# Will this change to a Trainium2 kernel pass its check?

The kernel runs 3 model parts in a row (unet, rnnt, qwen05) on the 8 cores of one Trainium2 chip. It is written with Tile and Bass and kept as a source tree under src/, which a build step joins into one file. The check builds it, runs it in the instruction-level simulator with the race detector on, and compares the outputs with a reference. The source before the change passes.

## The change

~~~diff
--- a/src/common/groupnorm.py
+++ b/src/common/groupnorm.py
@@ -5,30 +5,27 @@
 def stats(k, s, parts, t, first=0):
     for i, part in enumerate(parts):
         s.dve.up(k.nc.vector.bn_stats(out=t.stats[:, first + i, :], in_=part))
-def run(k, s, parts, h, outs, t, gain, bias, func, bank, pending=None):
-    nc, v, w, dve = k.nc, k.nc.vector, t.w, s.dve
+def center(k, ps, x, start, stop):
+    return k.nc.tensor.matmul(ps[0:80, 0:1], lhsT=k.c.centers[:], rhs=x, start=start, stop=stop)
+def run(k, s, parts, h, outs, t, gain, bias, func, banks, pending=False):
+    nc, v, w, dve, (ps, ps2) = k.nc, k.nc.vector, t.w, s.dve, (k.arena.banks(n) for n in banks)
     def then(inst):
         dve.wait(dve, dve.up(inst))
-    mean, var, shifted, scale, shift, dev, spread, root = (w[:, i : i + 1] for i in range(8))
-    ps = k.arena.banks(bank)
+    mean, var, shifted, scale, shift, square, spread, root, steep = (w[:, i : i + 1] for i in range(9))
+    dev, spreads = ps[0:80, 0:1], ps2[0:80, 0:1]
     dve.own()
-    then(v.bn_aggr(out=w[:, 0:2], in_=t.stats[:, 0 : len(parts), :]))
-    if pending is not None:
-        then(v.tensor_add(mean, mean, pending))
-    s.pe.wait(dve, dve.n)
-    dve.wait(s.pe, s.pe.up(nc.tensor.matmul(ps[0:80, 0:1], lhsT=k.c.centers[:], rhs=mean, start=True, stop=True)))
-    then(v.tensor_copy(dev, ps[0:80, 0:1]))
-    s.pe.wait(dve, dve.up(v.scalar_tensor_tensor(out=var, in0=dev, scalar=dev, in1=var, op0=ALU.mult, op1=ALU.add)))
-    done = s.pe.up(nc.tensor.matmul(ps[0:80, 1:2], lhsT=k.c.groups[:], rhs=var, start=True, stop=True))
+    s.pe.wait(dve, dve.up(v.bn_aggr(out=w[:, 0:2], in_=t.stats[:, 0 : len(parts), :])))
+    dve.wait(s.pe, s.pe.up(center(k, ps, mean, start=not pending, stop=True)))
+    nc.tensor.matmul(spreads, lhsT=k.c.groups[:], rhs=var, start=True, stop=False)
+    s.pe.wait(dve, dve.up(v.tensor_scalar(out=square, in0=dev, scalar1=dev, scalar2=None, op0=ALU.mult)))
+    done = s.pe.up(nc.tensor.matmul(spreads, lhsT=k.c.groups[:], rhs=square, start=False, stop=True))
     then(v.tensor_sub(shifted, mean, dev))
-    if pending is not None:
-        then(v.tensor_sub(shifted, shifted, pending))
     dve.wait(s.pe, done)
-    s.pool.wait(dve, dve.up(v.tensor_scalar(out=spread, in0=ps[0:80, 1:2], scalar1=EPS, scalar2=None, op0=ALU.add)))
+    s.pool.wait(dve, dve.up(v.tensor_scalar(out=spread, in0=spreads, scalar1=EPS, scalar2=None, op0=ALU.add)))
+    then(v.tensor_mul(steep, shifted, gain))
     dve.wait(s.pool, roots.inverse(k, s, root, spread))
-    then(v.tensor_mul(scale, root, gain))
-    n = dve.up(v.scalar_tensor_tensor(out=shift, in0=shifted, scalar=scale, in1=bias, op0=ALU.mult, op1=ALU.subtract, reverse1=True))
-    s.act.wait(dve, n)
+    dve.up(v.scalar_tensor_tensor(out=shift, in0=steep, scalar=root, in1=bias, op0=ALU.mult, op1=ALU.subtract, reverse1=True))
+    s.act.wait(dve, dve.up(v.tensor_mul(scale, root, gain)))
     if func == mybir.ActivationFunctionType.Identity:
         dve.own()
         last = dve.up(v.tensor_scalar(out=outs.pop(), in0=parts[-1], scalar1=scale, scalar2=shift, op0=ALU.mult, op1=ALU.add))
--- a/src/unet/conv.py
+++ b/src/unet/conv.py
@@ -1,14 +1,17 @@
 from src.unet import config as cf
 def uses(w, h, pair):
     return dict(pe=[w, *h, pair])
-def emit(k, s, w, h, pair):
+def emit(k, s, w, h, pair, x=None):
+    if x is not None:
+        for b in range(2):
+            k.nc.tensor.matmul(pair[0:80, b, 0 : cf.HALF], lhsT=k.c.ident[0:80, 0:80], rhs=x[:, b * cf.HALF : (b + 1) * cf.HALF], start=True, stop=False)
     parts = [(t, j, b) for t in range(cf.KT - 1) for j in (1, 0, 2) for b in range(2)] + [(cf.KT - 1, j, b) for b in range(2) for j in (1, 0, 2)]
     done = []
     for n, (t, j, b) in enumerate(parts):
         lo, hi = b * cf.HALF, b * cf.HALF + cf.HALF
         lo, hi = (max(lo, 1), hi) if j == 0 else (lo, min(hi, cf.T - 1)) if j == 2 else (lo, hi)
         out = pair[0:80, b, lo - b * cf.HALF : hi - b * cf.HALF]
-        mm = k.nc.tensor.matmul(out, lhsT=w[:, j, t, :], rhs=h[t][:, lo + j - 1 : hi + j - 1], start=n < 2, stop=(t, j) == (cf.KT - 1, 2))
+        mm = k.nc.tensor.matmul(out, lhsT=w[:, j, t, :], rhs=h[t][:, lo + j - 1 : hi + j - 1], start=n < 2 and x is None, stop=(t, j) == (cf.KT - 1, 2))
         if n == 0:
             k.stream.open(mm)
         if (t, j) == (cf.KT - 1, 2):
--- a/src/unet/norms.py
+++ b/src/unet/norms.py
@@ -6,8 +6,8 @@
 from src.common import turn
 from src.unet import config as cf
 from src.unet import conv
-ALU, ACTF = mybir.AluOpType, mybir.ActivationFunctionType
-BANK = 2
+ACTF = mybir.ActivationFunctionType
+BANKS = (2, 3)
 def halves(t):
     return [t[:, 0 : cf.HALF], t[:, cf.HALF : cf.T]]
 def banks(pair):
@@ -19,40 +19,40 @@
     if cf.FILL[n]:
         fill.run(k, k.arena.pairs[2], p.zeros, cf.FILL[n])
 def open_section(k, p, source, turned=()):
-    small = [*p.norm, *k.arena.over(BANK), k.c.groups, k.c.centers]
+    small = [*p.norm, *k.arena.over(*BANKS), k.c.groups, k.c.centers]
     return order.section(k, pe=[*small, *turned], dve=[*small, *source], pool=[p.w, k.c.neg_half], act=[p.w, *source])
-def convolved(k, p, source, w, h, pair):
-    return open_section(k, p, [pair, *source], conv.uses(w, h, pair)["pe"])
+def convolved(k, p, w, h, pair, n, x=None):
+    return open_section(k, p, [pair], [*conv.uses(w, h, pair)["pe"], p.pend[n], *([k.c.ident, x] if x else [])])
+def normed(k, s, p, w, h, pair, n, out, gain, bias, func, x=None):
+    groupnorm.center(k, k.arena.banks(BANKS[0]), p.pend[n][:], start=True, stop=False)
+    for b, done in enumerate(conv.emit(k, s, w, h, pair, x)):
+        s.dve.wait(s.pe, done)
+        groupnorm.stats(k, s, [banks(pair)[b]], p, b)
+    groupnorm.run(k, s, banks(pair), out, halves(out), p, p.col[gain], p.col[bias], func, BANKS, pending=True)
 def first(k, p):
     pair = k.arena.pairs[0]
     ps = turn.view(pair[:, 0, :], 80, cf.T)
-    with open_section(k, p, [pair, p.pend], [*p.rows, k.c.ident]) as s:
+    with open_section(k, p, [pair, *p.pend], [*p.rows, k.c.ident]) as s:
         groupnorm.stats(k, s, halves(ps), p)
-        s.dve.wait(s.dve, columns.to_columns(k, s, p.cols[:], [rows[:] for rows in p.rows], BANK))
-        s.dve.up(k.nc.vector.tensor_add(p.pend[:], p.col["b_c1c"], p.col["time"]))
-        groupnorm.run(k, s, halves(ps), p.h[0], halves(p.h[0]), p, p.col["g_r1"], p.col["b_r1"], ACTF.Silu, BANK)
+        s.dve.wait(s.dve, columns.to_columns(k, s, p.cols[:], [rows[:] for rows in p.rows], BANKS[0]))
+        s.dve.up(k.nc.vector.tensor_add(p.pend[0][:], p.col["b_c1c"], p.col["time"]))
+        s.dve.up(k.nc.vector.tensor_copy(p.pend[1][:], p.col["b_c2c"]))
+        s.dve.up(k.nc.vector.tensor_add(p.pend[2][:], p.col["b_c2c"], p.col["b_o"]))
+        groupnorm.run(k, s, halves(ps), p.h[0], halves(p.h[0]), p, p.col["g_r1"], p.col["b_r1"], ACTF.Silu, BANKS)
     send(k, p, 0)
     with order.section(k, dve=[pair, p.x]) as s:
         s.dve.up(k.nc.vector.tensor_copy(p.x[:], ps))
 def second(k, p, pair):
-    with convolved(k, p, [p.pend], p.w1, p.every[0], pair) as s:
-        for b, done in enumerate(conv.emit(k, s, p.w1, p.every[0], pair)):
-            s.dve.wait(s.pe, done)
-            groupnorm.stats(k, s, [banks(pair)[b]], p, b)
-        groupnorm.run(k, s, banks(pair), p.h[1], halves(p.h[1]), p, p.col["g_r2"], p.col["b_r2"], ACTF.Silu, BANK, pending=p.pend[:])
+    with convolved(k, p, p.w1, p.every[0], pair, 0) as s:
+        normed(k, s, p, p.w1, p.every[0], pair, 0, p.h[1], "g_r2", "b_r2", ACTF.Silu)
     send(k, p, 1)
 def third(k, p, pair, beside):
-    with convolved(k, p, [p.x, p.res], p.w2, p.every[1], pair) as s:
-        for b, done in enumerate(conv.emit(k, s, p.w2, p.every[1], pair)):
-            s.dve.wait(s.pe, done)
-            part = halves(p.x)[b]
-            s.dve.wait(s.dve, s.dve.up(k.nc.vector.scalar_tensor_tensor(
-                out=part, in0=banks(pair)[b], scalar=p.col["b_c2c"], in1=part, op0=ALU.add, op1=ALU.add)))
-            groupnorm.stats(k, s, [part], p, b)
-        groupnorm.run(k, s, halves(p.x), p.h[0], halves(p.h[0]), p, p.col["g_at"], p.col["b_at"], ACTF.Identity, BANK)
-        s.act.up(k.nc.scalar.activation(
-            out=p.res[:].rearrange("c r (n s) -> c n r s", s=16), in_=p.x[:].rearrange("c (n r s) -> c n r s", n=6, s=16),
-            func=ACTF.Identity, bias=p.col["b_o"], scale=1.0))
+    with convolved(k, p, p.w2, p.every[1], pair, 1, p.x) as s:
+        normed(k, s, p, p.w2, p.every[1], pair, 1, p.h[0], "g_at", "b_at", ACTF.Identity, p.x)
     send(k, p, 2, beside)
+    with order.section(k, act=[pair, p.res, p.pend[2]]) as s:
+        for b, part in enumerate(banks(pair)):
+            out = p.res[:].rearrange("c r (n s) -> c n r s", s=16)[:, 3 * b : 3 * b + 3, :, :]
+            s.act.up(k.nc.scalar.activation(out=out, in_=part.rearrange("c (n r s) -> c n r s", n=3, s=16), func=ACTF.Identity, bias=p.pend[2][:], scale=1.0))
     k.x.scatter([(cf.RESID, p.resid_d[:, :], p.res[:])], "R c S t -> S (R c) t")
 
--- a/src/unet/plan.py
+++ b/src/unet/plan.py
@@ -16,9 +16,9 @@
         self.rows = [put(f"u_rows{i}", [n, 80], BF16) for i, n in enumerate(cf.SPLIT)]
         self.qrows = put("u_qrows", [3, 128], BF16)
         self.cols, self.qcols = put("u_cols", [80, 10], F32), put("u_qcols", [128, 3], F32)
-        self.bq8, self.pend = put("u_bq8", [128, 2], F32), put("u_pend", [80, 1], F32)
-        self.stats, self.w = put("u_stats", [80, 2, 6], F32), put("u_w", [80, 8], F32)
-        self.x = put("u_x", [80, 768], F32)
+        self.bq8, self.pend = put("u_bq8", [128, 2], F32), [put(f"u_pend{i}", [80, 1], F32) for i in range(3)]
+        self.stats, self.w = put("u_stats", [80, 2, 6], F32), put("u_w", [80, 16], F32)
+        self.x = put("u_x", [80, 768], BF16)
         self.h = [put("u_h0", [80, 768], BF16), second]
         gathers = (put, k.arena.region("unet gathers"))
         self.every = [[place(f"u_every{n}{t}", [128, 768], BF16) for t in range(5)] for n, place in enumerate(gathers)]
~~~

## Review

The diff makes groupnorm.run take two banks, (2, 3), where norms.py passed bank 2 alone, and seeds PSUM with centers and ident matmuls. Which lines of src/ call groupnorm, place PSUM banks or pairs, or name the centers, ident and pend tiles?

~~~text
$ grep -rnE 'groupnorm\.|arena\.(banks|over|pairs)|def (banks|over|pairs|section)|c\.(centers|groups|ident|neg_half)|centers|\.pend\b|norms\.|conv\.emit' src
src/qwen05/down.py:8:        k, h, psum = self.k, self.h, [self.k.arena.pairs[n] for n in PAIRS]
src/qwen05/down.py:15:            ps = k.arena.pairs[PAIRS[i]]
src/qwen05/norm.py:11:        k, h, psum = self.k, self.h, self.k.arena.over(self.bank)
src/qwen05/norm.py:12:        return dict(pe=[h.h, k.c.ident, *psum], act=[h.bank, h.sq, h.norm, h.h], dve=[h.bank, h.norm, h.h, self.p.cols, *psum], pool=[h.norm, k.c.neg_half])
src/qwen05/norm.py:34:            ps = self.k.arena.banks(self.bank)
src/qwen05/norm.py:45:    psum = k.arena.over(2)
src/qwen05/norm.py:46:    pe = [rows, work.scaled, k.c.ident, *psum, *k.arena.over(cf.X)]
src/qwen05/norm.py:47:    with order.section(k, act=[rows, work.sq, n], pe=pe, dve=[rows, work.sq, work.scaled, n, p.cols, *psum], pool=[n, k.c.neg_half]) as s:
src/qwen05/norm.py:54:            mine = k.c.ident[0:64, 32 * h.g : 32 * h.g + 32]
src/qwen05/norm.py:60:        s.dve.wait(s.pe, s.pe.up(turn.blocks(k, k.arena.banks(2), [work.scaled[:, t * 128 : t * 128 + 128] for t in range(cf.FIRST // 128)], 64)))
src/qwen05/norm.py:61:        ps = turn.view(k.arena.banks(2), 128, cf.FIRST // 2).rearrange("p (k s) -> p k s", s=64)
src/qwen05/layer.py:18:            fill.run(k, k.arena.pairs[0], w.v, count)
src/qwen05/tables.py:9:    with order.section(k, pool=[p.mask, p.perm, p.fold, k.c.ident, k.c.ident32, p.same]) as s:
src/qwen05/tables.py:12:            s.pool.up(g.tensor_copy(p.perm[:, b * 32 : b * 32 + 32], k.c.ident[:, (b ^ 1) * 32 : (b ^ 1) * 32 + 32]))
src/qwen05/tables.py:14:        s.pool.up(g.tensor_copy(p.same[:], k.c.ident32[:, 0:16]))
src/qwen05/tables.py:17:            s.pool.up(g.tensor_tensor(out=p.same[:], in0=p.same[:], in1=k.c.ident32[:, 16 * r : 16 * r + 16], op=ALU.add))
src/qwen05/tables.py:23:    v, psum = k.nc.vector, k.arena.over(7)
src/qwen05/tables.py:24:    with order.section(k, pe=[p.rows, k.c.ident, *psum], dve=[p.cols, *psum]) as s:
src/qwen05/tables.py:29:    nc, v, psum = k.nc, k.nc.vector, k.arena.over(5, 6)
src/qwen05/tables.py:31:    with order.section(k, pe=[k.c.ident, *p.angles4, *psum], dve=dve) as s:
src/qwen05/tables.py:36:            ps = k.arena.banks(5 + n).bitcast(BF16)
src/qwen05/tables.py:38:                mm = nc.tensor.transpose(ps[:, i * 128 : i * 128 + 128], wide[:, i, :, :].rearrange("p b c -> p (b c)"), k.c.ident[:])
src/qwen05/project.py:17:        pe = [w.q, w.k, w.v, h.ht, h.vt, p.perm, k.c.ident, *h.raw, *k.arena.over(2, 4, 6)]
src/qwen05/project.py:18:        return dict(pe=pe, act=[*h.raw, p.cols, h.vt, h.v, *k.arena.over(2, 6)], dve=[*k.arena.over(4), *rope])
src/qwen05/project.py:21:        nc, v, pairs, at = k.nc, k.nc.vector, k.arena.pairs, slice(h.g * cf.HALF, (h.g + 1) * cf.HALF)
src/qwen05/project.py:22:        qk, swapped, vt = pairs[3], pairs[2], k.arena.banks(2)
src/qwen05/project.py:51:            mm = nc.tensor.transpose(turned[:, r * 128 : r * 128 + 128], h.vt[:, r * 128 : r * 128 + 128], k.c.ident[:])
src/qwen05/plan.py:15:        [self.bank], at = k.arena.over(cf.X), 2 * cf.ROWS * g
src/qwen05/plan.py:17:        self.both, self.x = k.arena.banks(cf.X)[self.span, 0 : cf.WIDE], [k.arena.banks(cf.X)[x, 0 : cf.WIDE] for x in self.rows]
src/qwen05/mixed.py:9:        k, h, psum = self.k, self.h, self.k.arena.over(BANK)
src/qwen05/mixed.py:10:        return dict(pe=[h.mixes, h.mixt, self.w.o, k.c.ident, *psum, h.bank], dve=[*psum, h.mixt])
src/qwen05/mixed.py:12:        k, h, n, turned = self.k, self.h, cf.ROWS, self.k.arena.banks(BANK)
src/qwen05/up.py:13:        pairs = [k.arena.pairs[n] for n in set(PAIRS[self.tiles])]
src/qwen05/up.py:22:            (lo, n), ps, sg = cf.HT[at], k.arena.pairs[PAIRS[at]], p.sg[at % 2]
src/qwen05/heads.py:19:        psum, known = k.arena.over(0, 2, 4, 6), [x for f in p.halves[: h.g + 1] for x in (f.k, f.v)]
src/qwen05/heads.py:20:        parts = dict(pe=[h.q, self.w.v, *known, p.mask, k.c.ident, *p.p, *p.pt, *psum], act=[*psum, h.soft, *p.p, *p.pt], dve=[*psum, h.soft, *p.pt, p.bv])
src/qwen05/heads.py:34:        scores = [k.arena.pairs[x][:, b : b + 1, :] for x in (0, 3) for b in range(2)]
src/schedule.py:37:        return calls, [r.w_back, r.state0, *k.arena.over(4)]
src/schedule.py:41:            fill.run(k, k.arena.pairs[2], r.w_in, qwen_config.FILL)
src/common/turn.py:6:        last = k.nc.tensor.transpose(ps[0:q, at + i * width : at + i * width + p], src, k.c.ident[0:p, 0:p])
(103 lines in all)
~~~

The listing stopped at 40 of 103 lines; it shows arena.pairs[2] filled in src/schedule.py line 41, but not the callers in src/unet. The diff rewrites src/unet/norms.py. How do the old sections, sends and fill.run of that file run around the convolutions, and which banks do they take?

~~~text
$ cat -n src/unet/norms.py | sed -n '1,60p'
1	from concourse import mybir
2	from src.common import columns
3	from src.common import fill
4	from src.common import groupnorm
5	from src.common import order
6	from src.common import turn
7	from src.unet import config as cf
8	from src.unet import conv
9	ALU, ACTF = mybir.AluOpType, mybir.ActivationFunctionType
10	BANK = 2
11	def halves(t):
12	    return [t[:, 0 : cf.HALF], t[:, cf.HALF : cf.T]]
13	def banks(pair):
14	    return [pair[0:80, b, 0 : cf.HALF] for b in range(2)]
15	def send(k, p, n, beside=lambda: None):
16	    x = n % 2
17	    k.x.gather([(cf.KT * x + t, out[:], p.h[x][t :: cf.KT, :]) for t, out in enumerate(p.every[x])], "R p t -> S (R p) t")
18	    beside()
19	    if cf.FILL[n]:
20	        fill.run(k, k.arena.pairs[2], p.zeros, cf.FILL[n])
21	def open_section(k, p, source, turned=()):
22	    small = [*p.norm, *k.arena.over(BANK), k.c.groups, k.c.centers]
23	    return order.section(k, pe=[*small, *turned], dve=[*small, *source], pool=[p.w, k.c.neg_half], act=[p.w, *source])
24	def convolved(k, p, source, w, h, pair):
25	    return open_section(k, p, [pair, *source], conv.uses(w, h, pair)["pe"])
26	def first(k, p):
27	    pair = k.arena.pairs[0]
28	    ps = turn.view(pair[:, 0, :], 80, cf.T)
29	    with open_section(k, p, [pair, p.pend], [*p.rows, k.c.ident]) as s:
30	        groupnorm.stats(k, s, halves(ps), p)
31	        s.dve.wait(s.dve, columns.to_columns(k, s, p.cols[:], [rows[:] for rows in p.rows], BANK))
32	        s.dve.up(k.nc.vector.tensor_add(p.pend[:], p.col["b_c1c"], p.col["time"]))
33	        groupnorm.run(k, s, halves(ps), p.h[0], halves(p.h[0]), p, p.col["g_r1"], p.col["b_r1"], ACTF.Silu, BANK)
34	    send(k, p, 0)
35	    with order.section(k, dve=[pair, p.x]) as s:
36	        s.dve.up(k.nc.vector.tensor_copy(p.x[:], ps))
37	def second(k, p, pair):
38	    with convolved(k, p, [p.pend], p.w1, p.every[0], pair) as s:
39	        for b, done in enumerate(conv.emit(k, s, p.w1, p.every[0], pair)):
40	            s.dve.wait(s.pe, done)
41	            groupnorm.stats(k, s, [banks(pair)[b]], p, b)
42	        groupnorm.run(k, s, banks(pair), p.h[1], halves(p.h[1]), p, p.col["g_r2"], p.col["b_r2"], ACTF.Silu, BANK, pending=p.pend[:])
43	    send(k, p, 1)
44	def third(k, p, pair, beside):
45	    with convolved(k, p, [p.x, p.res], p.w2, p.every[1], pair) as s:
46	        for b, done in enumerate(conv.emit(k, s, p.w2, p.every[1], pair)):
47	            s.dve.wait(s.pe, done)
48	            part = halves(p.x)[b]
49	            s.dve.wait(s.dve, s.dve.up(k.nc.vector.scalar_tensor_tensor(
50	                out=part, in0=banks(pair)[b], scalar=p.col["b_c2c"], in1=part, op0=ALU.add, op1=ALU.add)))
51	            groupnorm.stats(k, s, [part], p, b)
52	        groupnorm.run(k, s, halves(p.x), p.h[0], halves(p.h[0]), p, p.col["g_at"], p.col["b_at"], ACTF.Identity, BANK)
53	        s.act.up(k.nc.scalar.activation(
54	            out=p.res[:].rearrange("c r (n s) -> c n r s", s=16), in_=p.x[:].rearrange("c (n r s) -> c n r s", n=6, s=16),
55	            func=ACTF.Identity, bias=p.col["b_o"], scale=1.0))
56	    send(k, p, 2, beside)
57	    k.x.scatter([(cf.RESID, p.resid_d[:, :], p.res[:])], "R c S t -> S (R c) t")
~~~

The old norms.py declares BANK 2 in open_section, beside the pair handed in, and fills pairs[2] in send; first uses pairs[0], while second and third receive pair from a caller. Hazards: bank 3 or pair shared with others, pair read after send, lost waits in run. Which pairs does the caller in src/unet pass, and what beside does it run?

~~~text
$ cat -n src/unet/layer.py | sed -n '1,60p'
1	from src.unet import enter
2	from src.unet import heads
3	from src.unet import leave
4	from src.unet import norms
5	def run(k, p, during, ahead):
6	    pairs = k.arena.pairs
7	    enter.run(k, p)
8	    norms.first(k, p)
9	    def beside(stage):
10	        k.stream.early = 1
11	        during(stage)
12	        k.stream.early = 0
13	    beside("conv1")
14	    norms.second(k, p, pairs[0])
15	    beside("conv2")
16	    norms.third(k, p, pairs[3], lambda: during("norm3"))
17	    k.table("Exp")
18	    heads.run(k, p)
19	    during("heads")
20	    leave.residual(k, p)
21	    during("residual")
22	    leave.run(k, p, *ahead())
23	def send(k, p):
24	    leave.send(k, p)
~~~

Line 16 passes pairs[3] to norms.third, and beside runs during("norm3"). The new code reads pairs[3] into p.res after send has run beside, so anything that norm3 writes there would overwrite the convolution. What does src/schedule.py, the file the first listing named, run at stage norm3, and on which banks?

~~~text
$ cat -n src/schedule.py | sed -n '1,65p'
1	from src.common import fill
2	from src.common.kernel import Kernel
3	from src.qwen05 import config as qwen_config
4	from src.qwen05 import layer as qwen_layer
5	from src.qwen05 import load as qwen_load
6	from src.qwen05 import norm as qwen_norm
7	from src.qwen05 import plan as qwen_plan
8	from src.qwen05 import tables as qwen_tables
9	from src.rnnt import layer as rnnt_layer
10	from src.rnnt import load as rnnt_load
11	from src.rnnt import plan as rnnt_plan
12	from src.unet import layer as unet_layer
13	from src.unet import load as unet_load
14	from src.unet import plan as unet_plan
15	def run(tc, ins, outs):
16	    k = Kernel(tc, ins, outs)
17	    u, r, q = unet_plan.Plan(k), rnnt_plan.Plan(k), qwen_plan.Plan(k)
18	    w = [qwen_plan.Weights(k, i) for i in range(2)]
19	    send, beside = k.stream.send, k.stream.beside
20	    def in_unet(stage):
21	        if stage == "conv1":
22	            send(unet_load.second(k, u) + [by_sp] + rnnt_load.w_in(k, r, 1, 2))
23	            beside(values + rnnt_load.first(k, r))
24	            qwen_tables.fixed(k, q)
25	        elif stage == "norm3":
26	            rnnt_layer.prepare(k, r)
27	        elif stage == "conv2":
28	            send(rnnt_load.w_in(k, r, 2, 5))
29	            beside(qwen_load.vectors(k, q))
30	        elif stage == "heads":
31	            send(unet_load.fourth(k, u) + rnnt_load.second(k, r)[:1])
32	        elif stage == "residual":
33	            send(rnnt_load.second(k, r)[1:] + rnnt_load.third(k, r))
34	    def ahead():
35	        calls = rnnt_layer.ahead(k, r)
36	        gates.append(k.stream.opened)
37	        return calls, [r.w_back, r.state0, *k.arena.over(4)]
38	    def in_qwen(i, stage):
39	        if stage == "start":
40	            qwen_tables.angles(k, q)
41	            fill.run(k, k.arena.pairs[2], r.w_in, qwen_config.FILL)
42	        elif i == 0 and stage == "project b":
43	            send(qwen_load.up(k, w[0], 0))
44	        elif i == 0 and stage == "up a":
45	            send(qwen_load.down(k, w[0], 0) + qwen_load.projections(k, w[1], 1))
46	        elif i == 0 and stage == "up b":
47	            send(qwen_load.gate(k, w[1], 1))
48	        elif i == 1 and stage == "project a":
49	            send(qwen_load.mixed(k, w[1], 1, 0) + qwen_load.mixed(k, w[1], 1, 1))
50	        elif i == 1 and stage == "project b":
51	            send(qwen_load.up(k, w[1], 1))
52	            k.rows(1, enumerate(q.out1))
53	        elif i == 1 and stage == "up a":
54	            send(qwen_load.down(k, w[1], 1))
55	    with tc.manual_schedule(), k.x.open(u.shared + q.shared):
56	        send(unet_load.first(k, u) + rnnt_load.w_in(k, r, 0, 1))
57	        beside(unet_load.rows(k, u)[1])
58	        by_sp, alike, values = unet_load.third(k, u)
59	        beside(alike)
60	        k.table("Silu")
61	        gates = []
62	        unet_layer.run(k, u, in_unet, ahead)
63	        send(qwen_load.mixed(k, w[0], 0, 0) + qwen_load.mixed(k, w[0], 0, 1), gates * 2)
64	        k.table("Sigmoid")
65	        gates = rnnt_layer.steps(k, r, u.y, u.yrows, u.yout)
~~~

Line 26 answers: norm3 runs rnnt_layer.prepare; these lines do not show its banks. Banks of the rnnt code and of the placement code decide whether pairs[3] or bank 3 is overwritten. Where in src/rnnt do prepare and the code it calls take banks, pairs, over or region tiles?

~~~text
$ grep -rnE 'arena|def prepare|first\.|section\(|columns\.|BANK' src/rnnt
src/rnnt/down.py:4:    pair = k.arena.pairs[0]
src/rnnt/first.py:6:BANK = 6
src/rnnt/first.py:7:def prepare(k, p):
src/rnnt/first.py:8:    v, psum, banks = k.nc.vector, k.arena.over(BANK), k.arena.banks
src/rnnt/first.py:9:    with order.section(k, pe=[p.rows, *p.hc, k.c.ident, *psum], dve=[p.cols, p.seed, p.state0, p.cell, *psum]) as s:
src/rnnt/first.py:10:        for rows, out, bank in ((p.hc[0], p.state0[:], BANK), (p.hc[1], p.cell[:].rearrange("p t s -> p (t s)"), BANK + 1)):
src/rnnt/first.py:14:        s.dve.wait(s.dve, columns.to_columns(k, s, p.cols[:], [p.rows[:]], BANK))
src/rnnt/first.py:22:    with order.section(k, pe=[p.seed, p.state0, p.w_back, k.c.ident, *k.arena.over(*cf.BANKS)]) as s:
src/rnnt/config.py:8:BANKS = (3, 4, 5)
src/rnnt/lstm.py:8:    ps = k.arena.pairs[2][:].rearrange("p b c -> p (b c)") if g else k.arena.banks(cf.BANKS[0])
src/rnnt/lstm.py:35:    nc, v, a, psum = k.nc, k.nc.vector, k.nc.scalar, k.arena.over(*cf.BANKS)
src/rnnt/lstm.py:38:    with order.section(k, pe=[p.w_in, x, p.w_back, p.trail, *psum], act=[*work, *psum], dve=dve) as s:
src/rnnt/layer.py:10:    return first.ahead(k, p, cf.AHEAD)
src/rnnt/layer.py:11:def prepare(k, p):
src/rnnt/layer.py:12:    first.prepare(k, p)
src/rnnt/layer.py:21:    with order.section(k, **parts) as s:
src/rnnt/layer.py:23:        fill.emit(k, k.arena.banks(6), p.w_in, cf.FILL)
src/rnnt/project.py:8:    return [k.arena.pairs[0][0 : cf.ROWS, b, 0 : cf.HALF] for b in range(2)]
src/rnnt/project.py:16:    with order.section(k, pe=[x, p.bias, k.c.ident, k.arena.pairs[0]]) as s:
src/rnnt/project.py:28:    pair = k.arena.pairs[0]
src/rnnt/plan.py:1:from src.common.arena import BF16, F32
src/rnnt/plan.py:6:        put = k.arena.region("rnnt weights")
src/rnnt/plan.py:10:        put = k.arena.region("rnnt vectors")
src/rnnt/plan.py:14:        put = k.arena.region("rnnt rows")
src/rnnt/plan.py:16:        put = k.arena.region("rnnt work")
src/rnnt/plan.py:17:        state = k.arena.region("rnnt state")
src/rnnt/up.py:8:    psum = k.arena.over(2, 4, 6)
src/rnnt/up.py:11:    nc, v, banks, n = k.nc, k.nc.vector, k.arena.banks, cf.ROWS
~~~

The lines answer: first.prepare, src/rnnt/first.py lines 6 to 14, declares over(6) and also uses BANK + 1; ahead takes BANKS (3, 4, 5). Whether banks 6 and 7 are pairs[3], and whether bank 3 is in pairs[1], depends on k.arena. How does src/common/arena.py place banks and pairs, what does over return, and are regions reused?

~~~text
$ cat -n src/common/arena.py | sed -n '1,75p'
1	from concourse import mybir
2	F32, BF16 = mybir.dt.float32, mybir.dt.bfloat16
3	BYTES = {F32: 4, BF16: 2}
4	BANK = 512
5	KB = 1024
6	SIZE = 207 * KB + 512
7	REGIONS = {
8	    "consts": (0, 1.75),
9	    "tables": (1.75, 11.25),
10	    "unet out": (11.25, 12.5),
11	    "unet weights": (12.5, 27.5),
12	    "rnnt rows": (12.5, 15.25),
13	    "qwen first": (15.25, 22.5),
14	    "rnnt weights": (27.5, 109),
15	    "unet gathers": (54, 62),
16	    "unet convs": (62, 68.5),
17	    "qwen weights 1": (27.5, 70.5),
18	    "qwen half 0": (70.75, 97.75),
19	    "qwen shared": (97.75, 109),
20	    "qwen half 1": (109, 141.5),
21	    "unet work": (109, 145.5),
22	    "rnnt work": (109, 141.5),
23	    "rnnt vectors": (145.5, 151.5),
24	    "rnnt state": (165.5, 166.25),
25	    "rnnt out": (22.5, 27.5),
26	    "unet slots": (151.75, 161.75),
27	    "qwen weights 0": (162, 205),
28	    "zeros": (162, 164),
29	    "unet more": (164, 165.5),
30	    "angles": (205, 207.5),
31	    "qwen slots": (162, 190),
32	}
33	class Arena:
34	    def __init__(self, tc):
35	        self.nc = tc.nc
36	        self.slab = self.nc.alloc_sbuf_tensor("arena", [128, SIZE], mybir.dt.uint8)
37	        self.base = self.nc.sbuf_base - SIZE
38	        sizes = {0: 2, 2: 1, 3: 1, 4: 2, 6: 2}
39	        self.psum = {n: self.nc.alloc_psum_tensor(f"banks{n}", [128, count, BANK], F32) for n, count in sizes.items()}
40	        self.pairs = {n // 2: self.psum[n] for n in (0, 4, 6)}
41	    def banks(self, n):
42	        return self.psum[n][:, 0, :] if n in self.psum else self.psum[n - 1][:, 1, :]
43	    def over(self, *banks):
44	        return [t for n, t in self.psum.items() if not banks or {n, n + t.shape[1] - 1} & set(banks)]
45	    def region(self, name):
46	        return Region(self, *(int(kb * KB) for kb in REGIONS[name]))
47	class Region:
48	    def __init__(self, arena, at, end):
49	        self.arena, self.at, self.end = arena, at, end
50	    def __call__(self, name, shape, dtype):
51	        size = BYTES[dtype]
52	        for n in shape[1:]:
53	            size *= n
54	        at, self.at = self.at, self.at + -(-size // 32) * 32
55	        assert at % 32 == 0 and self.at <= self.end, (name, self.at / KB, self.end / KB)
56	        return self.arena.nc.alloc_sbuf_tensor_at(name, list(shape), dtype, offset=self.arena.base + at)
~~~

Line 38 gives bank 6 two banks, line 40 makes psum[6] pairs[3], and line 44 makes over(6) return that same tensor; banks 2 and 3 are separate single banks. The convolution result in pairs[3] therefore shares banks 6 and 7 with rnnt prepare. What does src/rnnt/first.py write there, in which partitions and columns, and on which engines?

~~~text
$ cat -n src/rnnt/first.py | sed -n '1,45p'
1	from src.common import columns
2	from src.common import order
3	from src.common import turn
4	from src.rnnt import config as cf
5	from src.rnnt import lstm
6	BANK = 6
7	def prepare(k, p):
8	    v, psum, banks = k.nc.vector, k.arena.over(BANK), k.arena.banks
9	    with order.section(k, pe=[p.rows, *p.hc, k.c.ident, *psum], dve=[p.cols, p.seed, p.state0, p.cell, *psum]) as s:
10	        for rows, out, bank in ((p.hc[0], p.state0[:], BANK), (p.hc[1], p.cell[:].rearrange("p t s -> p (t s)"), BANK + 1)):
11	            s.dve.wait(s.pe, s.pe.up(turn.blocks(k, banks(bank), [rows[:, m * 128 : m * 128 + 128] for m in range(cf.KT)], cf.SEQ)))
12	            s.dve.up(v.tensor_copy(out, turn.view(banks(bank), 128, cf.KT * cf.SEQ)))
13	        s.pe.wait(s.dve, s.dve.n)
14	        s.dve.wait(s.dve, columns.to_columns(k, s, p.cols[:], [p.rows[:]], BANK))
15	        at, bias = 0, p.col["b_in"].rearrange("p (g t) -> p g t", t=cf.KT)
16	        for tiles in cf.GROUPS:
17	            for lo, hi in ((0, 2), (3, 4), (2, 3)):
18	                n = (hi - lo) * len(tiles)
19	                s.dve.up(v.tensor_copy(p.seed[:, at : at + n].rearrange("p (g t) -> p g t", t=len(tiles)), bias[:, lo:hi, tiles[0] : tiles[-1] + 1]))
20	                at += n
21	def ahead(k, p, count):
22	    with order.section(k, pe=[p.seed, p.state0, p.w_back, k.c.ident, *k.arena.over(*cf.BANKS)]) as s:
23	        k.stream.open(lstm.seed(k, p))
24	        todo = lstm.first_step(k, p)
25	        for mm in todo[:count]:
26	            last = mm()
27	        s.pe.up(last)
28	    return todo[count:]
~~~

Lines 38 to 44 of src/common/arena.py put pairs[3] and over(6) on one tensor, so the overwrite hazard turns on order between sections. The diff opens a new act section on pair after send. How does order.section of src/common/order.py order a section against earlier sections that name the same tile?

~~~text
$ cat -n src/common/order.py | sed -n '1,75p'
1	from contextlib import contextmanager
2	class Line:
3	    def __init__(self, tc, engine, name):
4	        self.engine, self.sem, self.n = engine, tc.alloc_semaphore(name), 0
5	    def up(self, inst):
6	        inst.then_inc(self.sem, 1)
7	        self.n += 1
8	        return self.n
9	    def wait(self, other, n):
10	        if n > 0:
11	            self.engine.wait_ge(other.sem, n)
12	    def own(self):
13	        self.wait(self, self.n)
14	class Lines:
15	    def __init__(self, tc):
16	        nc = tc.nc
17	        self.pe, self.act, self.dve = Line(tc, nc.tensor, "pe"), Line(tc, nc.scalar, "act"), Line(tc, nc.vector, "dve")
18	        self.pool = Line(tc, nc.gpsimd, "pool")
19	        self.early = []
20	    def finished(self, line, n, *tensors):
21	        self.early.append((line, n, tensors))
22	def look(k, name):
23	    nc, t = k.nc, k.c.looks[name]
24	    if name == "act":
25	        nc.scalar.copy(t[0:1, 0:1], t[0:1, 4:5])
26	    else:
27	        (nc.vector if name == "dve" else nc.gpsimd).memset(t[0:1, 0:1], 0.0)
28	@contextmanager
29	def section(k, **uses):
30	    done, lines = {}, k.lines
31	    lines.early = []
32	    for name in uses:
33	        getattr(lines, name).n = 0
34	    with k.tc.tile_critical(done=done):
35	        for name in sorted(set(uses) - {"pe"}) if "pe" in uses else ():
36	            uses[name] = [*uses[name], k.c.looks[name]]
37	            look(k, name)
38	        yield lines
39	        for line, n, tensors in [(getattr(lines, e), getattr(lines, e).n, t) for e, t in uses.items()] + lines.early:
40	            done.setdefault((line.sem, n), []).extend(t[:] for t in tensors)
41	def joined(k, *stages):
42	    uses = {}
43	    for stage in stages:
44	        for line, tensors in stage.uses().items():
45	            uses[line] = uses.get(line, []) + tensors
46	    with section(k, **uses) as s:
47	        for stage in stages:
48	            stage.emit(s)
49	    for stage in stages:
50	        stage.send()
51	class Stage:
52	    def __init__(self, k):
53	        self.k = k
54	    def uses(self):
55	        return {}
56	    def send(self):
57	        pass
58	class Table(Stage):
59	    def __init__(self, k, func):
60	        self.k, self.func = k, func
61	    def emit(self, s):
62	        self.k.table(self.func)
~~~

In src/rnnt/first.py lines 9 to 14, PE transposes into banks 6 and 7 and DVE copies, with psum declared; in src/common/order.py line 40 each section lists its declared tensors under its semaphore counts. The memory hazard of u_w, u_pend and u_x is open: what regions of src/unet/plan.py hold them, and does norm include them?

~~~text
$ cat -n src/unet/plan.py | sed -n '1,60p'
1	from src.common.arena import BF16, F32
2	from src.unet import config as cf
3	class Plan:
4	    def __init__(self, k):
5	        put = k.arena.region("unet weights")
6	        self.wqk, self.wk2, self.wq2 = (put(f"u_w{n}", [128, 5, 128], BF16) for n in ("qk", "k2", "q2"))
7	        self.wv, self.bv = put("u_wv", [128, 5, 192], BF16), put("u_bv", [128, 192], BF16)
8	        self.wo = put("u_wo", [128, 5, 640], BF16)
9	        self.y, self.yrows = put("u_y", [128, 5, 96], BF16), put("u_yrows", [96, 640], BF16)
10	        self.yout = k.arena.region("unet out")("u_yout", [96, 640], BF16)
11	        put = k.arena.region("unet convs")
12	        self.w1, self.w2 = put("u_w1", [128, 3, 5, 80], BF16), put("u_w2", [128, 3, 5, 80], BF16)
13	        second = put("u_h1", [80, 768], BF16)
14	        put = k.arena.region("unet work")
15	        self.xs = put("u_xs", [128, 6, 80], BF16)
16	        self.rows = [put(f"u_rows{i}", [n, 80], BF16) for i, n in enumerate(cf.SPLIT)]
17	        self.qrows = put("u_qrows", [3, 128], BF16)
18	        self.cols, self.qcols = put("u_cols", [80, 10], F32), put("u_qcols", [128, 3], F32)
19	        self.bq8, self.pend = put("u_bq8", [128, 2], F32), put("u_pend", [80, 1], F32)
20	        self.stats, self.w = put("u_stats", [80, 2, 6], F32), put("u_w", [80, 8], F32)
21	        self.x = put("u_x", [80, 768], F32)
22	        self.h = [put("u_h0", [80, 768], BF16), second]
23	        gathers = (put, k.arena.region("unet gathers"))
24	        self.every = [[place(f"u_every{n}{t}", [128, 768], BF16) for t in range(5)] for n, place in enumerate(gathers)]
25	        self.res = put("u_res", [80, 8, 96], F32)
26	        self.mine = put("u_mine", [128, 5, 96], BF16)
27	        self.q, self.k = put("u_q", [64, 768], BF16), put("u_k", [64, 768], BF16)
28	        self.q2, self.k2, self.v = put("u_q2", [128, 96], BF16), put("u_k2", [128, 768], BF16), put("u_v", [128, 6, 192], BF16)
29	        self.p = [place(f"u_p{i}", [128, 768], BF16) for i, place in enumerate((put, put, k.arena.region("unet more")))]
30	        self.pt = [put(f"u_pt{i}", [128, 768], BF16) for i in range(2)]
31	        self.soft = put("u_soft", [128, 8, 4], F32)
32	        self.mix, self.last = [put(f"u_mix{t}", [128, 64], BF16) for t in range(6)], put("u_last", [96, 128], BF16)
33	        self.mixes, self.mixt = put("u_mixes", [96, 8, 64], BF16), put("u_mixt", [128, 5, 96], BF16)
34	        self.resid = put("u_resid", [128, 5, 96], F32)
35	        self.zeros = k.arena.region("zeros")("u_zeros", [128, 512], F32)
36	        k.nc.vector.memset(self.zeros[:], 0.0)
37	        self.slots = k.arena.region("unet slots")("u_slots", [96, 8, 640], BF16)
38	        self.resid_d = k.nc.dram_tensor("u_resid_d", [640, 96], F32)
39	        self.col = {n: self.cols[:, i : i + 1] for i, n in enumerate(cf.GAINS)}
40	        self.norm = [self.stats, self.w, self.cols]
41	        self.shared = [*self.every[0], *self.every[1], self.resid_d, self.mixes, self.slots]
~~~

The lines answer: all three tiles lie in unet work; per partition u_pend grows by 64 bytes and u_w by 32 after rounding, u_x shrinks from 3072 to 1536, so the space used in the region shrinks; norm holds stats, w and cols. Whether the act section waits for prepare rests on tile_critical. Where is its handling of done?

~~~text
$ grep -rnE 'tile_critical|manual_schedule|done: *dict|Overwrit|overwritten' docs
(library or docs, not printed)
~~~

The grep shows where docs/trainium-docs/programming-models/02-tile.md treats it: critical sections from line 118 with done at line 140, and manual order at line 184, where listed engines issue in written order. Does the section text make the act section wait for the PE and DVE accesses that prepare declares on pairs[3]?

~~~text
$ cat -n docs/trainium-docs/programming-models/02-tile.md | sed -n '116,190p'
(library or docs, not printed)
~~~

The text answers yes for sections with done=: Tile has a body instruction wait for prior work on its tensors, code that later depends on a listed tile waits for the listed value, and under manual order without engines= each engine issues as written, so the act read follows prepare. The rewritten groupnorm.run is still open for lost waits. How do the unchanged lines around the hunk in src/common/groupnorm.py read, including the ends on ACT and DVE?

~~~text
$ cat -n src/common/groupnorm.py | sed -n '1,60p'
1	from concourse import mybir
2	from src.common import roots
3	ALU = mybir.AluOpType
4	EPS = 1e-6
5	def stats(k, s, parts, t, first=0):
6	    for i, part in enumerate(parts):
7	        s.dve.up(k.nc.vector.bn_stats(out=t.stats[:, first + i, :], in_=part))
8	def run(k, s, parts, h, outs, t, gain, bias, func, bank, pending=None):
9	    nc, v, w, dve = k.nc, k.nc.vector, t.w, s.dve
10	    def then(inst):
11	        dve.wait(dve, dve.up(inst))
12	    mean, var, shifted, scale, shift, dev, spread, root = (w[:, i : i + 1] for i in range(8))
13	    ps = k.arena.banks(bank)
14	    dve.own()
15	    then(v.bn_aggr(out=w[:, 0:2], in_=t.stats[:, 0 : len(parts), :]))
16	    if pending is not None:
17	        then(v.tensor_add(mean, mean, pending))
18	    s.pe.wait(dve, dve.n)
19	    dve.wait(s.pe, s.pe.up(nc.tensor.matmul(ps[0:80, 0:1], lhsT=k.c.centers[:], rhs=mean, start=True, stop=True)))
20	    then(v.tensor_copy(dev, ps[0:80, 0:1]))
21	    s.pe.wait(dve, dve.up(v.scalar_tensor_tensor(out=var, in0=dev, scalar=dev, in1=var, op0=ALU.mult, op1=ALU.add)))
22	    done = s.pe.up(nc.tensor.matmul(ps[0:80, 1:2], lhsT=k.c.groups[:], rhs=var, start=True, stop=True))
23	    then(v.tensor_sub(shifted, mean, dev))
24	    if pending is not None:
25	        then(v.tensor_sub(shifted, shifted, pending))
26	    dve.wait(s.pe, done)
27	    s.pool.wait(dve, dve.up(v.tensor_scalar(out=spread, in0=ps[0:80, 1:2], scalar1=EPS, scalar2=None, op0=ALU.add)))
28	    dve.wait(s.pool, roots.inverse(k, s, root, spread))
29	    then(v.tensor_mul(scale, root, gain))
30	    n = dve.up(v.scalar_tensor_tensor(out=shift, in0=shifted, scalar=scale, in1=bias, op0=ALU.mult, op1=ALU.subtract, reverse1=True))
31	    s.act.wait(dve, n)
32	    if func == mybir.ActivationFunctionType.Identity:
33	        dve.own()
34	        last = dve.up(v.tensor_scalar(out=outs.pop(), in0=parts[-1], scalar1=scale, scalar2=shift, op0=ALU.mult, op1=ALU.add))
35	        s.finished(dve, last, h)
36	    for part, out in zip(parts, outs):
37	        n = s.act.up(nc.scalar.activation(out=out, in_=part, func=func, scale=scale, bias=shift))
38	    s.finished(s.act, n, h)
~~~

The old run of groupnorm.py, lines 14 to 38, opens with dve.own() and ends with s.finished, which records the ACT count and, for Identity, a DVE count; the hunk keeps a wait at each crossing between engines that it edits. The firing hazard is pairs[3], read by ACT after norm3. Does the check report wrong values?

## Verdict

1. The change adds x into the convolution's PSUM with an ident matmul, moves the biases into u_pend tiles, and reads pairs[3] into p.res in a new ACT section after send(k, p, 2, beside).
2. Before, norms.py lines 47 to 55 put the sum into p.x in SBUF and read p.x into p.res inside the third section, before line 56 called send.
3. layer.py line 16 passes pairs[3] and beside runs norm3; schedule.py lines 25 and 26 call rnnt_layer.prepare, which calls first.prepare (rnnt/layer.py lines 11 and 12).
4. rnnt/first.py lines 6 to 14 transpose on PE into banks 6 and 7. In arena.py lines 38 to 44 those banks are pairs[3] and over(6) returns that tensor. This fires.
5. Both sections declare the tensor and schedule.py line 55 has each engine keep written order. With order.py line 40 and the tile_critical rules, ACT waits for prepare, so it is likely no race: it reads prepare's data into p.res.
6. SBUF is closed: plan.py lines 19 to 21 lose more in u_x (1536 bytes) than u_pend and u_w gain (96).
7. Banks 2 and 3 are separate tensors, both declared by over(*BANKS); the run hunk keeps a wait at each crossing between engines.
8. Open: the dtype of turn.blocks and the code of roots.inverse, columns and conv.emit's tail were not read. Weighed as minor.

Forecast: wrong values.

## The check

~~~text
tile_stack_unet_rnnt_qwen05.py: 47 modules, 1619 lines
Relative error of output 0 in the simulator: 2.839e-01
Relative error of output 1 in the simulator: 3.424e-01
Relative error of output 2 in the simulator: 3.482e-01
E   AssertionError: relative error 2.839481e-01 > 2e-2 in output 0
E   assert 0.2839480595060056 < 0.02
1 failed
~~~

## Finding the cause

The check answers yes: output 0 misses the tolerance, 2.839e-01 against 2e-2. The remedy could move prepare off pairs[3], to banks that are free between third's convolution and the ACT read. Where in src/unet are PSUM pairs or banks taken, so that pairs[0] can be judged?

~~~text
$ grep -rnE 'arena\.(banks|over|pairs)|pairs\[|BANKS?\b' src/unet
src/unet/layer.py:6:    pairs = k.arena.pairs
src/unet/layer.py:14:    norms.second(k, p, pairs[0])
src/unet/layer.py:16:    norms.third(k, p, pairs[3], lambda: during("norm3"))
src/unet/project.py:13:    banks, every = k.arena.over(), p.every[0]
src/unet/project.py:18:    nc, v, pairs, every = k.nc, k.nc.vector, k.arena.pairs, p.every[0]
src/unet/project.py:25:        for w, pair in ((p.wqk, pairs[0]), (p.wk2, pairs[3])):
src/unet/project.py:28:                if pair is pairs[0] and t == b == 0:
src/unet/project.py:34:    q = s.act.up(nc.scalar.activation(out=p.q[:].rearrange(TWO, b=2), in_=pairs[0][0:64, :, 0 : cf.HALF], func=ACTF.Identity, scale=0.125, bias=p.bq8[0:64, 0:1]))
src/unet/project.py:36:    keys = s.dve.up(v.tensor_scalar(out=p.k[:].rearrange(TWO, b=2), in0=pairs[0][64:128, :, 0 : cf.HALF], scalar1=p.qcols[64:128, 0:1], scalar2=None, op0=ALU.add))
src/unet/project.py:38:    s.act.up(nc.scalar.activation(out=p.k2[:].rearrange(TWO, b=2), in_=pairs[3][:, :, 0 : cf.HALF], func=ACTF.Identity, scale=1.0, bias=p.qcols[:, 1:2]))
src/unet/project.py:40:        ps = k.arena.banks(3 + b)
src/unet/project.py:46:    ps = k.arena.banks(2)[:, 0 : cf.MINE]
src/unet/leave.py:8:    nc, banks, psum = k.nc, k.arena.banks, k.arena.over(0, 2)
src/unet/enter.py:4:    pair = k.arena.pairs[0]
src/unet/heads.py:26:        counts = attend.run(k, s, items(p), p.p, p.pt, p.soft, None, [k.arena.pairs[n] for n in (0, 3, 2)], (2, 3), (2, 3), 448, 2, fill=(p.every[0][0], cf.STEP_FILL), beside=beside)
src/unet/norms.py:10:BANKS = (2, 3)
src/unet/norms.py:20:        fill.run(k, k.arena.pairs[2], p.zeros, cf.FILL[n])
src/unet/norms.py:22:    small = [*p.norm, *k.arena.over(*BANKS), k.c.groups, k.c.centers]
src/unet/norms.py:27:    groupnorm.center(k, k.arena.banks(BANKS[0]), p.pend[n][:], start=True, stop=False)
src/unet/norms.py:31:    groupnorm.run(k, s, banks(pair), out, halves(out), p, p.col[gain], p.col[bias], func, BANKS, pending=True)
src/unet/norms.py:33:    pair = k.arena.pairs[0]
src/unet/norms.py:37:        s.dve.wait(s.dve, columns.to_columns(k, s, p.cols[:], [rows[:] for rows in p.rows], BANKS[0]))
src/unet/norms.py:41:        groupnorm.run(k, s, halves(ps), p.h[0], halves(p.h[0]), p, p.col["g_r1"], p.col["b_r1"], ACTF.Silu, BANKS)
~~~

In src/unet, pairs[0] serves enter, first, second, project.py lines 25 to 36, heads.py line 26 and leave, where sections declare it; third takes pairs[3], so pairs[0] is likely idle at norm3. The sizes of turn.blocks and columns must fit a bank, and the matmul constants must be right. What do those helpers in src/common show?

~~~text
$ grep -rnE 'ps|banks|centers|groups|ident\b|def ' src/common
src/common/turn.py:2:def blocks(k, bank, sources, width, at=0):
src/common/turn.py:3:    ps = bank.bitcast(BF16)
src/common/turn.py:6:        last = k.nc.tensor.transpose(ps[0:q, at + i * width : at + i * width + p], src, k.c.ident[0:p, 0:p])
src/common/turn.py:8:def view(bank, rows, cols):
src/common/arena.py:34:    def __init__(self, tc):
src/common/arena.py:39:        self.psum = {n: self.nc.alloc_psum_tensor(f"banks{n}", [128, count, BANK], F32) for n, count in sizes.items()}
src/common/arena.py:40:        self.pairs = {n // 2: self.psum[n] for n in (0, 4, 6)}
src/common/arena.py:41:    def banks(self, n):
src/common/arena.py:42:        return self.psum[n][:, 0, :] if n in self.psum else self.psum[n - 1][:, 1, :]
src/common/arena.py:43:    def over(self, *banks):
src/common/arena.py:44:        return [t for n, t in self.psum.items() if not banks or {n, n + t.shape[1] - 1} & set(banks)]
src/common/arena.py:45:    def region(self, name):
src/common/arena.py:48:    def __init__(self, arena, at, end):
src/common/arena.py:50:    def __call__(self, name, shape, dtype):
src/common/stream.py:9:def whole(tensor, source):
src/common/stream.py:11:def size(load):
src/common/stream.py:16:def pieces(load):
src/common/stream.py:21:    def __init__(self, k):
src/common/stream.py:27:    def open(self, inst):
src/common/stream.py:31:    def send(self, groups, gates=()):
src/common/stream.py:32:        gates, parts = [*gates] + [self.opened + self.early] * (len(groups) - len(gates)), []
src/common/stream.py:33:        for gate, group in zip(gates, groups):
src/common/stream.py:52:    def beside(self, loads):
src/common/order.py:3:    def __init__(self, tc, engine, name):
src/common/order.py:5:    def up(self, inst):
src/common/order.py:9:    def wait(self, other, n):
src/common/order.py:12:    def own(self):
src/common/order.py:15:    def __init__(self, tc):
src/common/order.py:18:        self.pool = Line(tc, nc.gpsimd, "pool")
src/common/order.py:20:    def finished(self, line, n, *tensors):
src/common/order.py:22:def look(k, name):
src/common/order.py:27:        (nc.vector if name == "dve" else nc.gpsimd).memset(t[0:1, 0:1], 0.0)
src/common/order.py:29:def section(k, **uses):
src/common/order.py:41:def joined(k, *stages):
src/common/order.py:52:    def __init__(self, k):
src/common/order.py:54:    def uses(self):
src/common/order.py:56:    def send(self):
src/common/order.py:59:    def __init__(self, k, func):
src/common/order.py:61:    def emit(self, s):
src/common/roots.py:2:def inverse(k, s, out, x, at=0):
(102 lines in all)
~~~

turn.blocks writes through a BF16 bitcast of whichever bank is passed; the 40 printed lines did not show the constants or columns. The size of the error, 2.839e-01, fits foreign data but other sources stay open. Where in src/ are centers, groups and to_columns defined and used?

~~~text
$ grep -rnE 'centers|groups *=|\.groups|def to_columns|looks *=' src
src/common/consts.py:9:        self.groups = put("groups", [80, 80], F32)
src/common/consts.py:11:        self.centers, self.scratch = put("centers", [80, 80], F32), put("scratch", [1, 8], F32)
src/common/consts.py:12:        self.looks = {name: put(f"look_{name}", [1, 8], F32) for name in ("act", "dve", "pool")}
src/common/consts.py:20:        wide = self.groups[:].rearrange("p (g i) -> p g i", i=20)
src/common/consts.py:21:        g.memset(self.groups[:], 1.0 / 20)
src/common/consts.py:24:        g.tensor_tensor(out=self.centers[:], in0=self.ident32[0:80, 0:80], in1=self.groups[:], op=ALU.subtract)
src/common/columns.py:2:def to_columns(k, s, cols, parts, bank):
src/common/exchange.py:9:        with self.k.tc.collective(replica_groups=GROUPS, shared_outs=[t[:] for t in outs], sems=RING + LANES) as self.cc:
src/common/groupnorm.py:9:    return k.nc.tensor.matmul(ps[0:80, 0:1], lhsT=k.c.centers[:], rhs=x, start=start, stop=stop)
src/common/groupnorm.py:19:    nc.tensor.matmul(spreads, lhsT=k.c.groups[:], rhs=var, start=True, stop=False)
src/common/groupnorm.py:21:    done = s.pe.up(nc.tensor.matmul(spreads, lhsT=k.c.groups[:], rhs=square, start=False, stop=True))
src/unet/norms.py:22:    small = [*p.norm, *k.arena.over(*BANKS), k.c.groups, k.c.centers]
~~~

src/common/consts.py lines 20 to 24 make groups from 1/20 and centers as identity minus groups, so the seeded mean subtracts as the rewrite needs, and to_columns is at src/common/columns.py line 2. prepare passes it BANK too. Which banks and columns does to_columns write, and do its waits depend on the bank number?

~~~text
$ cat -n src/common/columns.py | sed -n '1,30p'
1	from src.common import turn
2	def to_columns(k, s, cols, parts, bank):
3	    ps, at, width = k.arena.banks(bank), 0, parts[0].shape[1]
4	    for rows in parts:
5	        mm = turn.blocks(k, ps, [rows], rows.shape[0], at)
6	        at += rows.shape[0]
7	    s.dve.wait(s.pe, s.pe.up(mm))
8	    return s.dve.up(k.nc.vector.tensor_copy(cols, turn.view(ps, width, at)))
~~~

src/common/columns.py lines 2 to 8 answer: to_columns uses the bank passed in, and its waits do not depend on that number. Every bank named in first.prepare comes from BANK, so one line moves prepare to pairs[0]. Do the outputs meet the tolerance once the convolution in pairs[3] is kept until ACT reads it?

The message names relative errors, 2.839e-01 in output 0 against 2e-2. The new ACT section in norms.third reads pairs[3] into p.res after send(k, p, 2, beside). In between, beside runs norm3 (src/unet/layer.py line 16, src/schedule.py lines 25 and 26), which calls first.prepare. With BANK = 6, src/rnnt/first.py lines 8 to 14 transpose rnnt rows into banks 6 and 7, which src/common/arena.py lines 38 to 42 make the two halves of pairs[3]. Both sections declare that tensor, so ACT waits for prepare and reads overwritten bytes as the residual, in order. The diff's move of the residual behind send set it off, since the old code read p.x in SBUF before send. BANK = 0 puts prepare in pairs[0], whose tensor over(0) declares.

~~~diff
--- a/src/rnnt/first.py
+++ b/src/rnnt/first.py
@@ -3,7 +3,7 @@
 from src.common import turn
 from src.rnnt import config as cf
 from src.rnnt import lstm
-BANK = 6
+BANK = 0
 def prepare(k, p):
     v, psum, banks = k.nc.vector, k.arena.over(BANK), k.arena.banks
     with order.section(k, pe=[p.rows, *p.hc, k.c.ident, *psum], dve=[p.cols, p.seed, p.state0, p.cell, *psum]) as s:
~~~

The check likely passes: pairs[3] keeps the convolution until ACT has copied it into p.res, prepare writes pairs[0], which second has finished with, and the later section in project.py declares that pair. All three relative errors should fall below 2e-2, with no race reported.

~~~text
tile_stack_unet_rnnt_qwen05.py: 47 modules, 1619 lines
Relative error of output 0 in the simulator: 2.669e-03
Relative error of output 1 in the simulator: 3.640e-03
Relative error of output 2 in the simulator: 4.242e-03
1 passed
~~~

## Why

In the changed src/unet/norms.py, third leaves its sum in pairs[3], and a new ACT section reads that pair into p.res after send has run beside. That call reaches first.prepare, where BANK = 6 in src/rnnt/first.py sent PE transposes into banks 6 and 7, the two halves of pairs[3] in src/common/arena.py. The run reported relative errors of 2.839e-01, 3.424e-01 and 3.482e-01, and its output named no race. Changing only BANK to 0 brought them to 2.669e-03, 3.640e-03 and 4.242e-03, and the check passed, which ties the failure to where prepare works.

With prepare on pairs[3], the check passed when the residual was taken from p.x in SBUF before send and failed when it was taken from pairs[3] after beside, while that late read passed once prepare worked in pairs[0].

Read before the verdict: src/unet/norms.py:1-60, src/unet/layer.py:1-60, src/schedule.py:1-65, src/common/arena.py:1-75, src/rnnt/first.py:1-45, src/common/order.py:1-75, src/unet/plan.py:1-60, docs/trainium-docs/programming-models/02-tile.md:116-190, src/common/groupnorm.py:1-60.
